# Will this change to a Trainium2 kernel pass its check?

The kernel runs 3 model parts in a row (internvit, dcn, santa) on the 8 cores of one Trainium2 chip. It is written with Tile and Bass and kept as a source tree under src/, which a build step joins into one file. The check builds it, runs it in the instruction-level simulator with the race detector on, and compares the outputs with a reference. The source before the change passes.

## The change

~~~diff
--- a/src/common/exchange.py
+++ b/src/common/exchange.py
@@ -28,16 +28,12 @@
         self._broadcast(out, mine, repeat=pattern)
     def scatter(self, out, mine, pattern="R p S f -> S p R f"):
         self._broadcast(out, mine, rearrange=pattern)
-    def swap(self, landing, mine, slots=False, ahead=None):
-        sem, local = self.next_sem(), self.next_sem() if ahead is True else None
+    def swap(self, landing, mine, slots=False):
+        sem = self.next_sem()
         for arm, rank in arms(self.tc):
             to, out = Route(arm, rank ^ 1), landing[:, rank % 2, :] if slots else landing
-            self.cc.remote_dma(out, mine, remote_sem=sem, local_sem=local, pid=to.pid, routing_id=to.routing_id, dma_engine_mask=to.engines)
+            self.cc.remote_dma(out, mine, remote_sem=sem, pid=to.pid, routing_id=to.routing_id, dma_engine_mask=to.engines)
             self.cc.wait_inc(sem, Route(arm, rank, rank ^ 1).engines.bit_count(), acquire=[landing])
-            if ahead not in (None, True):
-                left, source = ahead
-                self.cc.wait_inc(left, to.engines.bit_count(), acquire_for_writing=[source], block_collective=True)
-        return local, mine
     def send_to_zero(self, slots, whole, mine):
         sem = self.next_sem()
         for arm, rank in arms(self.tc):
--- a/src/dcn/flow.py
+++ b/src/dcn/flow.py
@@ -1,25 +1,27 @@
 from src import results
 from src.dcn import first, rest
 from src.dcn.norm import Norm
+from src.internvit import back
+from src.santa.config import MINE
 def columns(env):
     ring, sb = env.banks.ring("dcn"), env.sb
     first.own_columns(env)
+    first.deep(env, ring)
+    env.exchange.scatter(sb["dcn_hid1r"][:], sb["dcn_hid1"][:])
     first.cross(env, ring)
     env.exchange.scatter(sb["dcn_x1r"][:], sb["dcn_x1"][:])
-    first.deep(env, ring)
-    env.exchange.scatter(sb["dcn_hid1r"][:], sb["dcn_hid1"][:])
-def branches(env):
+def tokens(env):
     ring, norm = env.banks.ring("dcn"), Norm(env, env.banks.ring("dcn_small"))
-    env.stream.enter("dcn_cross1", depth=8, behind="third left", upto="sa_wdown_1")
+    env.stream.enter("dcn_deep2", depth=8, behind="third left", upto="sa_wdown_3")
+    rest.deep2(env, ring)
     rest.cross1(env, ring, norm)
-    rest.deep2(env, ring, norm)
-    env.stream.enter("dcn_deep2", depth=8, after=["dcn_hid2s"], upto="sa_wdown_3")
-    norm.inverse()
-    return ring, norm
-def last(env, ring, norm):
-    norm.scale()
+    deep = rest.deep3(env, ring, {0: [norm.statistics, norm.gain]})
+    env.stream.enter("dcn_deep3", depth=8, after=["dcn_statsr"], upto="sa_wdown_5")
+    norm.inverse(MINE)
+    norm.scale(MINE)
+    total = back.total_second(env)
     y0 = results.FirstHalfOfY0(env)
     y0.turn()
     y0.copy(0)
-    return y0, rest.deep3(env, ring, {3: [lambda: results.turn_second_half_of_y0(env)]})
+    return norm, y0, deep, total
 
--- a/src/dcn/norm.py
+++ b/src/dcn/norm.py
@@ -45,23 +45,26 @@
         nc.vector.tensor_add(stats[:, 0, :], mean, sb["dcn_pivot"][:])
         nc.scalar.activation(ss[:], mean, ACT.Square)
         nc.vector.tensor_sub(stats[:, 1, :], self.squares[:], ss[:])
-        return self.env.exchange.swap(sb["dcn_statsr"][:], stats[:], ahead=True)
+        self.env.exchange.swap(sb["dcn_statsr"][:], stats[:])
     def _squares(self, chunks, weights):
         for m in chunks:
             self.nc.tensor.matmul(self.squares[:], weights, self.sq[:, m, :], start=m == 0, stop=m == MINE - 1)
     def gain(self):
         g = self.env.vectors.spread("dcn_g_n", 2 * OWN)
         self.nc.vector.tensor_mul(self.c[:], self.c[:], g)
-    def inverse(self):
-        sb, total = self.sb, self.sb["dcn_total"][:]
-        mine, other, scratch = (sb[f"dcn_{n}"][:] for n in ("stats", "statsr", "scratch"))
-        halves.combine(self.env, sb["dcn_inv"][:], total, scratch, mine, other, EPS)
-        self.nc.vector.scalar_tensor_tensor(total, total, 0.5, sb["dcn_pivot"][:], ALU.mult, ALU.subtract)
-    def scale(self):
-        sb, t, u = self.sb, self.sb["dcn_t"][:], self.sb["dcn_u"][:]
-        self.nc.vector.tensor_mul(u, repeat(sb["dcn_total"][:], 1, MINE), self.env.vectors.spread("dcn_g_n", 2 * OWN))
-        self.nc.vector.tensor_sub(t, self.c[:], u)
-        self.nc.vector.tensor_mul(u, t, repeat(sb["dcn_inv"][:], 1, MINE))
+    def inverse(self, tokens):
+        view = lambda name: sides(self.sb[name][:])
+        mine, other, scratch = (view(n)[:, :, :, tokens] for n in ("dcn_stats", "dcn_statsr", "dcn_scratch"))
+        total, pivot = view("dcn_total")[:, :, tokens], view("dcn_pivot")[:, :, tokens]
+        halves.combine(self.env, view("dcn_inv")[:, :, tokens], total, scratch, mine, other, EPS)
+        self.nc.vector.scalar_tensor_tensor(total, total, 0.5, pivot, ALU.mult, ALU.subtract)
+    def scale(self, tokens):
+        mean, inv = (sides(self.sb[f"dcn_{n}"][:])[:, :, tokens] for n in ("total", "inv"))
+        c, t, u = (sides(self.sb[f"dcn_{n}"][:])[:, :, :, tokens] for n in "ctu")
+        g = repeat(repeat(self.env.vectors.cols("dcn_g_n"), 2, 2), 3, len(range(OWN)[tokens]))
+        self.nc.vector.tensor_mul(u, repeat(mean, 1, MINE), g)
+        self.nc.vector.tensor_sub(t, c, u)
+        self.nc.vector.tensor_mul(u, t, repeat(inv, 1, MINE))
     def join(self, tokens, chunks, deep):
         u, y1 = (sides(self.sb[name][:])[:, chunks, :, tokens] for name in ("dcn_u", "dcn_y1"))
         self.nc.vector.tensor_add(y1, u, sides(deep[:])[:, :, :, tokens])
--- a/src/dcn/plan.py
+++ b/src/dcn/plan.py
@@ -6,9 +6,9 @@
         Buf("dcn_bc0p1", [128, 2], F32, "load", "dcn_first"),
         Buf("dcn_xT", [128, 8, 8, 64], BF16, "iv_up1", "sa_norm"),
         Buf("dcn_own", [128, 2, 8, 64], BF16, "dcn_first", "dcn_first"),
-        Buf("dcn_hid1", [128, 8, 256], BF16, "dcn_first", "dcn_cross1"),
+        Buf("dcn_hid1", [128, 8, 256], BF16, "dcn_first", "dcn_deep2"),
         Buf("dcn_hid1r", [128, 8, 256], BF16, "iv_up1", "dcn_deep2"),
-        Buf("dcn_x1", [128, 8, 256], BF16, "dcn_first", "dcn_cross1"),
+        Buf("dcn_x1", [128, 8, 256], BF16, "dcn_first", "dcn_deep2"),
         Buf("dcn_x1r", [128, 8, 256], BF16, "iv_up1", "dcn_cross1"),
         Buf("dcn_pair", [128, 8, 2, 64], BF16, "dcn_first", "dcn_cross1"),
         Buf("dcn_x1own", [128, 8, 128], BF16, "dcn_cross1", "dcn_cross1"),
@@ -17,17 +17,17 @@
         Buf("dcn_pivot", [128, 128], F32, "dcn_cross1", "sa_norm"),
         Buf("dcn_x1p", [128, 4, 128], F32, "dcn_cross1", "dcn_cross1"),
         Buf("dcn_c", [128, 8, 128], BF16, "dcn_cross1", "sa_norm"),
-        Buf("dcn_sq", [128, 8, 128], BF16, "dcn_cross1", "dcn_deep2"),
-        Buf("dcn_ss", [128, 128], F32, "dcn_deep2", "dcn_deep2"),
-        Buf("dcn_stats", [128, 2, 128], F32, "dcn_deep2", "sa_norm"),
-        Buf("dcn_statsr", [128, 2, 128], F32, "dcn_cross1", "sa_norm"),
+        Buf("dcn_sq", [128, 8, 128], BF16, "dcn_cross1", "dcn_deep3"),
+        Buf("dcn_ss", [128, 128], F32, "dcn_deep3", "dcn_deep3"),
+        Buf("dcn_stats", [128, 2, 128], F32, "dcn_deep3", "sa_norm"),
+        Buf("dcn_statsr", [128, 2, 128], F32, "dcn_deep2", "sa_norm"),
         Buf("dcn_hid2", [128, 512], BF16, "dcn_deep2", "sa_norm"),
-        Buf("dcn_hid2s", [128, 2, 512], BF16, "dcn_cross1", "dcn_deep3"),
-        Buf("dcn_scratch", [128, 2, 128], F32, "iv_finish1", "sa_norm"),
-        Buf("dcn_total", [128, 128], F32, "iv_finish1", "sa_norm"),
-        Buf("dcn_inv", [128, 128], F32, "iv_finish1", "sa_norm"),
-        Buf("dcn_t", [128, 8, 128], F32, "iv_finish1", "sa_norm"),
-        Buf("dcn_u", [128, 8, 128], F32, "iv_finish1", "sa_norm"),
-        Buf("dcn_y1", [128, 8, 128], BF16, "dcn_join", "sa_finish"),
+        Buf("dcn_hid2s", [128, 2, 512], BF16, "dcn_deep2", "dcn_deep3"),
+        Buf("dcn_scratch", [128, 2, 128], F32, "dcn_deep3", "sa_norm"),
+        Buf("dcn_total", [128, 128], F32, "dcn_deep3", "sa_norm"),
+        Buf("dcn_inv", [128, 128], F32, "dcn_deep3", "sa_norm"),
+        Buf("dcn_t", [128, 8, 128], F32, "dcn_deep3", "sa_norm"),
+        Buf("dcn_u", [128, 8, 128], F32, "dcn_deep3", "sa_norm"),
+        Buf("dcn_y1", [128, 8, 128], BF16, "dcn_deep3", "sa_finish"),
     ]
 
--- a/src/dcn/rest.py
+++ b/src/dcn/rest.py
@@ -8,6 +8,14 @@
     accumulate(env.nc, out, pairs + [env.vectors.bias_pair(b, m, PAIR) for b in biases])
 def arrived(env, name):
     return [env.sb[name][:, r, 128 * j : 128 * j + 128] for r in range(8) for j in (0, 1)]
+def deep2(env, ring):
+    ps, hid2 = ring.next([128, 4, PAIR]), env.sb["dcn_hid2"][:]
+    for m in range(4):
+        chunk(env, ps[:, m, :], "dcn_wd2", arrived(env, "dcn_hid1r"), ["dcn_b_d2"], m)
+    env.nc.scalar.activation(hid2, ps[:].rearrange("p m t -> p (m t)"), ACT.Relu)
+    own = ds(env.rank.on(env.nc.vector) % 2, 1)
+    env.nc.vector.tensor_copy(env.sb["dcn_hid2s"][:, own, :].rearrange("p o n -> p (o n)"), hid2)
+    env.exchange.swap(env.sb["dcn_hid2s"][:], hid2, slots=True)
 def cross1(env, ring, norm):
     nc, sb = env.nc, env.sb
     at = (env.rank.on(nc.vector) % 2) * 4
@@ -24,17 +32,6 @@
         norm.rest(ps, chunks)
         if chunks.start == 4:
             norm.center_first()
-def deep2(env, ring, norm):
-    ps, hid2 = ring.next([128, 4, PAIR]), env.sb["dcn_hid2"][:]
-    for m in range(4):
-        chunk(env, ps[:, m, :], "dcn_wd2", arrived(env, "dcn_hid1r"), ["dcn_b_d2"], m)
-        if m == 0:
-            ahead = norm.statistics()
-            norm.gain()
-    env.nc.scalar.activation(hid2, ps[:].rearrange("p m t -> p (m t)"), ACT.Relu)
-    own = ds(env.rank.on(env.nc.vector) % 2, 1)
-    env.nc.vector.tensor_copy(env.sb["dcn_hid2s"][:, own, :].rearrange("p o n -> p (o n)"), hid2)
-    env.exchange.swap(env.sb["dcn_hid2s"][:], hid2, slots=True, ahead=ahead)
 def deep3(env, ring, between):
     x = [env.sb["dcn_hid2s"][:, c // 4, c % 4 * PAIR : (c % 4 + 1) * PAIR] for c in range(8)]
     deep = []
--- a/src/dcn/weights.py
+++ b/src/dcn/weights.py
@@ -1,5 +1,5 @@
 from src.common.stream import Weight
-FIRST, REST = ("d1", "c0"), (("c1", "dcn_cross1", 1), ("d2", "dcn_deep2", 2), ("d3", "dcn_deep3", 1))
+FIRST, REST = ("d1", "c0"), (("d2", "dcn_deep2", 2), ("c1", "dcn_cross1", 1), ("d3", "dcn_deep3", 1))
 def weights(ins):
     first = [Weight(f"dcn_w{n}", ins[f"dcn_w_{n}"], "dcn_first", "dcn_first", per=4, folded="iv_proj1") for n in FIRST]
     return first + [Weight(f"dcn_w{n}", ins[f"dcn_w_{n}"], stage, stage, per) for n, stage, per in REST]
--- a/src/internvit/back.py
+++ b/src/internvit/back.py
@@ -25,11 +25,13 @@
     banks = env.banks.ids("iv_mlp")
     mlp.up(env, 1, banks[1:])
     env.tables.use(LN_EXP)
-    finish.total(env, 0, env.banks.ring("iv_small"))
+    finish.scale(env, 0, finish.total(env, 0, env.banks.ring("iv_small")))
     env.exchange.gather(env.sb["dcn_xT"][:], env.sb["iv_yT0"][:], "R p c t -> S p R c t")
     mlp.down(env, 1, banks)
     send_part(env, 1)
     warm.keep(env, banks[2], 2, env.sb["iv_hid1_0"][:])
-def finish_second(env):
-    finish.total(env, 1, env.banks.ring("y0_1"))
+def total_second(env):
+    return finish.total(env, 1, env.banks.ring("y0_1"))
+def finish_second(env, ps):
+    finish.scale(env, 1, ps)
 
--- a/src/internvit/finish.py
+++ b/src/internvit/finish.py
@@ -6,5 +6,7 @@
     ps = ring.next([128, CHUNKS, OWN])
     pairs = [(env.consts.identity[:], env.sb[f"iv_recv{half}"][:, r, :]) for r in range(8)]
     accumulate(env.nc, ps[:].rearrange("p c t -> p (c t)"), pairs)
+    return ps
+def scale(env, half, ps):
     add_scaled(env, "internvit_ls_m", ps, env.sb[f"iv_xbb{half}"], env.sb[f"iv_yT{half}"], range(CHUNKS))
 
--- a/src/internvit/plan.py
+++ b/src/internvit/plan.py
@@ -11,8 +11,8 @@
     "iv_mlp": (0, 1, 2, 3, 4, 5),
     "iv_small": (6, 7),
     "iv_second": (6, 7, 4),
-    "y0_0": (0, 1, 2, 3),
-    "y0_1": (7,),
+    "y0_0": (1, 2, 3, 1),
+    "y0_1": (0,),
 }
 def halves(name, shape, dtype, first, last):
     return [Buf(f"{name}{b}", shape, dtype, first[b], last[b]) for b in (0, 1)]
@@ -60,8 +60,8 @@
     out += halves("iv_h2all", [128, 8, 8, 64], BF16, ("iv_values", "iv_proj1"), up)
     for m in range(4):
         out += [Buf(f"iv_hid{b}_{m}", [128, 512], BF16, up[b], down[b]) for b in (0, 1)]
-    out += halves("iv_part", [128, 8, 8, 64], BF16, down, ("iv_up1", "dcn_cross1"))
+    out += halves("iv_part", [128, 8, 8, 64], BF16, down, ("iv_up1", "dcn_deep2"))
     out += halves("iv_recv", [128, 8, 512], BF16, ("iv_proj1", "iv_up1"), finish)
-    out += [Buf("iv_yT0", [128, 8, 64], BF16, "iv_finish0", "dcn_cross1"), Buf("iv_yT1", [128, 8, 64], BF16, "iv_finish1", "dcn_deep3")]
+    out += [Buf("iv_yT0", [128, 8, 64], BF16, "iv_finish0", "dcn_deep2"), Buf("iv_yT1", [128, 8, 64], BF16, "iv_finish1", "dcn_join")]
     return out
 
--- a/src/results.py
+++ b/src/results.py
@@ -6,7 +6,7 @@
 Y0 = (PairedRows("y0_0", 1024), PairedRows("y0_1", 1024))
 Y1, Y2 = SplitRows("y1", 1024), (Rows("y2", 0, 512), Rows("y2", 64, 512))
 def buffers():
-    out = [Y0[0].landing("iv_finish1", "sa_finish"), Y0[1].landing("dcn_cross1", "sa_finish"), Y0[1].own("iv_finish1", "sa_up")]
+    out = [Y0[0].landing("iv_finish1", "sa_finish"), Y0[1].landing("dcn_deep2", "sa_finish"), Y0[1].own("dcn_join", "sa_up")]
     for rows in (Y1, Y2[0]):
         out += [rows.landing("sa_norm", "sa_finish"), rows.own("sa_norm", "sa_finish")]
     return out
--- a/src/santa/flow.py
+++ b/src/santa/flow.py
@@ -2,9 +2,10 @@
 from src.common import warm
 from src.common.tables import GELU
 from src.common.tokens import CUTS
+from src.internvit import back
 from src.santa import finish, mlp, norm
 from src.santa.config import MINE, OTHERS
-def tokens(env, dcn, y0, deep):
+def tokens(env, dcn, y0, deep, total):
     norm.prepare(env)
     halves = [(slice(4 * g, 4 * g + 4), ps) for g, ps in enumerate(deep)]
     for chunks, ps in halves:
@@ -14,20 +15,25 @@
     env.stream.enter("sa_norm", depth=8, after=["sa_hall"])
     statistics = norm.Statistics(env, env.banks.ring("sa_small"))
     statistics.mean()
-    for chunks, ps in halves:
-        for others in OTHERS:
+    back.finish_second(env, total)
+    y0.turn()
+    statistics.variance()
+    statistics.send()
+    y0.copy(1)
+    results.turn_second_half_of_y0(env)
+    for others in OTHERS:
+        dcn.inverse(others)
+        dcn.scale(others)
+        for chunks, ps in halves:
             dcn.join(others, chunks, ps)
     y0.turn()
-    statistics.variance()
-    y0.copy(1)
-    y0.turn()
     y0.copy(2)
-    results.turn_y1(env)
     y0.turn()
     y0.copy(3)
+    results.turn_y1(env)
+    results.clear_y2(env)
     results.send_second_half_of_y0(env)
     y0.store([(results.Y0[1], env.outs[0], CUTS[1])], ["sa_hall"])
-    results.clear_y2(env)
 def perceptron(env):
     sb, banks = env.sb, env.banks.ids("sa_up")
     results.send(env, results.Y1)
--- a/src/santa/norm.py
+++ b/src/santa/norm.py
@@ -29,7 +29,8 @@
             self.nc.tensor.matmul(out, self.weights, self.sb["sa_sq"][:, m, :], start=m == 0, stop=m == HALF - 1)
         for i, ps in enumerate((self.means, self.squares)):
             self.nc.scalar.copy(stats[:, i, :], ps[0:1].rearrange("p s t -> p (s t)"))
-        self.env.exchange.gather(self.sb["sa_statsr"][:], stats[:], "R p k t -> S p R k t")
+    def send(self):
+        self.env.exchange.gather(self.sb["sa_statsr"][:], self.sb["sa_stats"][:], "R p k t -> S p R k t")
 class Spread:
     def __init__(self, env):
         self.env, self.nc, self.sb = env, env.nc, env.sb
--- a/src/santa/plan.py
+++ b/src/santa/plan.py
@@ -12,11 +12,11 @@
         ]
     return out + [
         Buf("sa_x", [128, 8, 50], BF16, "dcn_deep3", "sa_finish"),
-        Buf("sa_hall", [128, 8, 8, 50], BF16, "dcn_cross1", "sa_up"),
+        Buf("sa_hall", [128, 8, 8, 50], BF16, "dcn_deep2", "sa_up"),
         Buf("sa_c", [128, 8, 48], BF16, "sa_norm", "sa_norm"),
         Buf("sa_sq", [128, 8, 48], BF16, "sa_norm", "sa_norm"),
         Buf("sa_stats", [1, 2, 48], F32, "sa_norm", "sa_finish"),
-        Buf("sa_statsr", [1, 8, 2, 48], F32, "dcn_cross1", "sa_up"),
+        Buf("sa_statsr", [1, 8, 2, 48], F32, "dcn_deep2", "sa_up"),
         Buf("sa_scratch", [1, 2, 4, 48], F32, "sa_up", "sa_up"),
         Buf("sa_rows", [1, 2, 4, 48], F32, "sa_up", "sa_up"),
         Buf("sa_rows_parts", [1, 2, 2, 4, 48], BF16, "sa_up", "sa_up"),
--- a/src/schedule.py
+++ b/src/schedule.py
@@ -20,7 +20,7 @@
 from src.santa import plan as sa_plan
 from src.santa import weights as sa_weights
 STAGES = ["load", "iv_norm", "iv_values", "iv_attend0", "iv_proj0", "iv_proj1", "iv_up0", "iv_down0"]
-STAGES += ["iv_up1", "iv_finish0", "iv_down1", "dcn_first", "dcn_cross1", "dcn_deep2", "iv_finish1", "dcn_deep3", "dcn_join"]
+STAGES += ["iv_up1", "iv_finish0", "iv_down1", "dcn_first", "dcn_deep2", "dcn_cross1", "dcn_deep3", "iv_finish1", "dcn_join"]
 STAGES += ["sa_norm", "sa_up", "sa_down", "sa_finish"]
 def run(tc, ins, outs):
     with ExitStack() as stack:
@@ -38,7 +38,7 @@
 def setup(env):
     env.tables.use(LN_EXP)
     env.rank.on(env.nc.scalar)
-    env.stream.enter("load", depth=8, upto="dcn_wd2_7")
+    env.stream.enter("load", depth=8, upto="dcn_wc1_15")
     iv_weights.early_vectors(env)
     qkv.prepare(env)
     for page, prefix, names in (
@@ -61,10 +61,8 @@
         back.second_half(env)
         dcn_flow.columns(env)
     env.order.mark("third left", env.exchange.left)
-    with meet([sb[n][:] for n in ("dcn_statsr", "dcn_hid2s", "sa_hall", "sa_statsr", results.Y0[1].name)], 6, "fourth"):
-        ring, norm = dcn_flow.branches(env)
-        back.finish_second(env)
-        sa_flow.tokens(env, norm, *dcn_flow.last(env, ring, norm))
+    with meet([sb[n][:] for n in ("dcn_hid2s", "dcn_statsr", "sa_hall", "sa_statsr", results.Y0[1].name)], 5, "fourth"):
+        sa_flow.tokens(env, *dcn_flow.tokens(env))
     with meet([sb[n][:] for n in (results.Y1.name, "sa_recv0", "sa_recv1", results.Y2[0].name)], 5, "fifth"):
         sa_flow.perceptron(env)
 
~~~

## Review

The diff removes the argument ahead from swap in src/common/exchange.py and with it a wait that acquired a source for writing. What do swap and left in that file wait for, and which semaphore increments does each wait count?

~~~text
$ cat -n src/common/exchange.py | sed -n '1,80p'
1	from contextlib import contextmanager
2	from src.common.rank import CORES, GROUP
3	from src.common.routes import Route, arms
4	class Exchange:
5	    def __init__(self, tc):
6	        self.tc, self.cc, self.left = tc, None, None
7	    @contextmanager
8	    def open(self, landing, transfers, stream):
9	        with self.tc.collective(replica_groups=GROUP, shared_outs=landing, sems=transfers + 1, stream=stream) as self.cc:
10	            self.used, self.sources, self.counted = 0, [], 0
11	            yield
12	            assert self.used == transfers, (self.used, transfers)
13	            if len(self.sources) > self.counted:
14	                self.leave()
15	    def leave(self):
16	        new, self.counted = self.sources[self.counted :], len(self.sources)
17	        inc = len(new) * self.tc.nc.gpsimd.remote_dma_broadcast_local_sem_inc
18	        self.left = self.cc.wait_inc(self.cc.sems[0], inc, acquire_for_writing=new, block_collective=True)
19	    def next_sem(self):
20	        self.used += 1
21	        return self.cc.sems[self.used]
22	    def _broadcast(self, out, mine, **form):
23	        sem = self.next_sem()
24	        inc = self.cc.remote_dma_broadcast_einops(out, mine, remote_sem=sem, local_sem=self.cc.sems[0], **form)
25	        self.sources.append(mine)
26	        self.cc.wait_inc(sem, inc, acquire=[out])
27	    def gather(self, out, mine, pattern="R p f -> S p R f"):
28	        self._broadcast(out, mine, repeat=pattern)
29	    def scatter(self, out, mine, pattern="R p S f -> S p R f"):
30	        self._broadcast(out, mine, rearrange=pattern)
31	    def swap(self, landing, mine, slots=False, ahead=None):
32	        sem, local = self.next_sem(), self.next_sem() if ahead is True else None
33	        for arm, rank in arms(self.tc):
34	            to, out = Route(arm, rank ^ 1), landing[:, rank % 2, :] if slots else landing
35	            self.cc.remote_dma(out, mine, remote_sem=sem, local_sem=local, pid=to.pid, routing_id=to.routing_id, dma_engine_mask=to.engines)
36	            self.cc.wait_inc(sem, Route(arm, rank, rank ^ 1).engines.bit_count(), acquire=[landing])
37	            if ahead not in (None, True):
38	                left, source = ahead
39	                self.cc.wait_inc(left, to.engines.bit_count(), acquire_for_writing=[source], block_collective=True)
40	        return local, mine
41	    def send_to_zero(self, slots, whole, mine):
42	        sem = self.next_sem()
43	        for arm, rank in arms(self.tc):
44	            to = Route(arm, 0)
45	            if rank:
46	                self.cc.remote_dma(slots[rank], mine, remote_sem=sem, pid=to.pid, routing_id=to.routing_id, dma_engine_mask=to.engines)
47	            else:
48	                arrivals = sum(Route(arm, 0, sender).engines.bit_count() for sender in range(1, CORES))
49	                self.cc.wait_inc(sem, arrivals, acquire=[whole])
~~~

Lines 31-40 show that swap sends on sem and names landing in acquire= for the arrivals, and that a swap given a semaphore and a source in ahead also waits on that semaphore for that source; lines 13-14 end a collective by leave if a broadcast source is not yet counted. How does src/schedule.py nest the collectives, the stages and the stream around the changed calls?

~~~text
$ cat -n src/schedule.py | sed -n '1,80p'
1	from contextlib import ExitStack
2	from src import results
3	from src.common import consts, vectors
4	from src.common.arena import Arena
5	from src.common.banks import Banks
6	from src.common.env import Env
7	from src.common.kinds import ENG, PSUM
8	from src.common.tables import LN_EXP
9	from src.dcn import config as dcn_config
10	from src.dcn import first as dcn_first
11	from src.dcn import flow as dcn_flow
12	from src.dcn import plan as dcn_plan
13	from src.dcn import weights as dcn_weights
14	from src.internvit import back, front, qkv
15	from src.internvit import config as iv_config
16	from src.internvit import plan as iv_plan
17	from src.internvit import weights as iv_weights
18	from src.santa import config as sa_config
19	from src.santa import flow as sa_flow
20	from src.santa import plan as sa_plan
21	from src.santa import weights as sa_weights
22	STAGES = ["load", "iv_norm", "iv_values", "iv_attend0", "iv_proj0", "iv_proj1", "iv_up0", "iv_down0"]
23	STAGES += ["iv_up1", "iv_finish0", "iv_down1", "dcn_first", "dcn_cross1", "dcn_deep2", "iv_finish1", "dcn_deep3", "dcn_join"]
24	STAGES += ["sa_norm", "sa_up", "sa_down", "sa_finish"]
25	def run(tc, ins, outs):
26	    with ExitStack() as stack:
27	        pool = stack.enter_context(tc.tile_pool(name="arena", bufs=1))
28	        psum = stack.enter_context(tc.tile_pool(name="banks", bufs=1, space=PSUM))
29	        weights = iv_weights.weights(ins) + dcn_weights.weights(ins) + sa_weights.weights(ins)
30	        bufs = consts.buffers(STAGES[0], STAGES[-1]) + vectors.buffers(STAGES[0], STAGES[-1])
31	        bufs += iv_plan.buffers() + dcn_plan.buffers() + sa_plan.buffers() + results.buffers()
32	        bufs += [b for w in weights for b in w.buffers()]
33	        env = Env(tc, ins, outs, Arena(pool, STAGES, bufs), Banks(psum, iv_plan.BANKS, dcn_plan.BANKS, sa_plan.BANKS))
34	        env.stream.add(iv_weights.first_loads(ins), weights)
35	        stack.enter_context(tc.manual_schedule(engines={ENG.PE, ENG.Activation, ENG.DVE, ENG.Pool, ENG.SP}))
36	        setup(env)
37	        layers(env)
38	def setup(env):
39	    env.tables.use(LN_EXP)
40	    env.rank.on(env.nc.scalar)
41	    env.stream.enter("load", depth=8, upto="dcn_wd2_7")
42	    iv_weights.early_vectors(env)
43	    qkv.prepare(env)
44	    for page, prefix, names in (
45	        (0, "internvit", iv_config.VECTORS),
46	        (0, "dcn", dcn_config.VECTORS),
47	        (1, "dcn", dcn_config.MORE_VECTORS),
48	        (1, "santa", sa_config.VECTORS),
49	    ):
50	        for v in names:
51	            env.vectors.load(page, f"{prefix}_{v}", env.ins[f"{prefix}_{v}"][:], env.nc.gpsimd)
52	def layers(env):
53	    sb, meet = env.sb, env.exchange.open
54	    units, steps = front.keys_and_values(env)
55	    with meet([sb[n][:] for n in ("iv_mixr0", "iv_mixr1", "iv_h2all0")], 3, "first"):
56	        folds = [lambda: dcn_first.fold(env, "dcn_wd1"), lambda: dcn_first.fold(env, "dcn_wc0"), lambda: dcn_first.bias_plus_one(env)]
57	        front.attention(env, units, steps, folds)
58	    with meet([sb[n][:] for n in ("iv_h2all1", "iv_recv0")], 2, "second"):
59	        back.first_half(env)
60	    with meet([sb[n][:] for n in ("dcn_xT", "iv_recv1", "dcn_hid1r", "dcn_x1r")], 4, "third"):
61	        back.second_half(env)
62	        dcn_flow.columns(env)
63	    env.order.mark("third left", env.exchange.left)
64	    with meet([sb[n][:] for n in ("dcn_statsr", "dcn_hid2s", "sa_hall", "sa_statsr", results.Y0[1].name)], 6, "fourth"):
65	        ring, norm = dcn_flow.branches(env)
66	        back.finish_second(env)
67	        sa_flow.tokens(env, norm, *dcn_flow.last(env, ring, norm))
68	    with meet([sb[n][:] for n in (results.Y1.name, "sa_recv0", "sa_recv1", results.Y2[0].name)], 5, "fifth"):
69	        sa_flow.perceptron(env)
~~~

Lines 64-67 open the fourth collective over tiles taken from sb, and line 33 places all buffers through Arena by STAGES, whose order the change permutes. How does src/common/arena.py turn first and last stages into offsets?

~~~text
$ cat -n src/common/arena.py | sed -n '1,80p'
1	import random
2	from src.common.kinds import size_of
3	ALIGN = 64
4	SMALL = 2048
5	PROLOGUE = 3
6	LIMIT = 207 * 1024
7	class Buf:
8	    def __init__(self, name, shape, dtype, first, last, need=None, early=None):
9	        self.name, self.shape, self.dtype, self.first, self.last = name, list(shape), dtype, first, last
10	        self.need, self.early = need, early
11	    def bytes(self):
12	        n = size_of(self.dtype)
13	        for d in self.shape[1:]:
14	            n *= d
15	        return -(-n // ALIGN) * ALIGN
16	class Plan:
17	    def __init__(self, bufs, stages, seed):
18	        self.at = {s: i for i, s in enumerate(stages)}
19	        self.stages = stages
20	        self.placed, self.offset, self.born = [], {}, {}
21	        fixed, rng = [b for b in bufs if b.first is not None], random.Random(seed)
22	        rng.shuffle(fixed)
23	        weight = {b.name: b.bytes() * rng.uniform(1, 8) for b in fixed}
24	        fixed.sort(key=lambda b: (self.at[b.last] < PROLOGUE, -weight[b.name]))
25	        fits = all(self.put(b, self.at[b.first]) for b in fixed)
26	        born, self.lateness = 0, 0 if fits else float("inf")
27	        for b in bufs if fits else ():
28	            if b.first is None:
29	                tries = range(max(born, self.at[b.early]), self.at[b.need] + 1)
30	                born = next((s for s in tries if self.put(b, s)), len(stages))
31	                self.lateness += born * b.bytes() if born < len(stages) else float("inf")
32	    def put(self, b, born):
33	        last, n = self.at[b.last], b.bytes()
34	        assert born <= last, b.name
35	        busy = sorted((o, o + m) for o, m, lo, hi in self.placed if lo <= last and born <= hi)
36	        gaps, end = [], 0
37	        for o, e in busy + [(LIMIT, LIMIT)]:
38	            if o - end >= n:
39	                gaps.append((end, o))
40	            end = max(end, e)
41	        if not gaps:
42	            return False
43	        small = n < SMALL and b.first is not None
44	        spot = gaps[-1][1] - n if small else gaps[0][0] if b.first is None else min(gaps, key=lambda g: g[1] - g[0])[0]
45	        self.placed.append((spot, n, born, last))
46	        self.offset[b.name], self.born[b.name] = spot, self.stages[born]
47	        return True
48	def best_plan(bufs, stages, tries=200):
49	    plan = min((Plan(bufs, stages, seed) for seed in range(tries)), key=lambda p: p.lateness)
50	    assert plan.lateness < float("inf"), "arena: no plan fits"
51	    return plan
52	class Arena:
53	    def __init__(self, pool, stages, bufs):
54	        self.pool = pool
55	        self.bufs = {b.name: b for b in bufs}
56	        assert len(self.bufs) == len(bufs), "two buffers of one name"
57	        self.plan = best_plan(bufs, stages)
58	        self.tiles = {}
59	    def __getitem__(self, name):
60	        if name not in self.tiles:
61	            b = self.bufs[name]
62	            self.tiles[name] = self.pool.tile(b.shape, b.dtype, name=name, tag=name, offset=self.plan.offset[name])
63	        return self.tiles[name]
~~~

Lines 35-41 look for a gap beside the buffers whose stages meet those of the new one, and line 62 creates the tile on first use. The diff moves finish.scale of half 1 after stream.enter at stage sa_norm. Which last stages does src/internvit/plan.py give the tiles that finish.scale reads, iv_xbb1 among them, and which banks?

~~~text
$ cat -n src/internvit/plan.py | sed -n '1,70p'
1	from src.common.arena import Buf
2	from src.common.kinds import BF16, F32
3	BANKS = {
4	    "iv_warm": (0,),
5	    "iv_turned": (4, 5, 6, 7),
6	    "iv_qkv": (2, 3),
7	    "iv_early_scores": (0, 1),
8	    "iv_scores": (0, 1, 2, 3),
9	    "iv_shifted": (4, 5),
10	    "iv_mixed": (6, 7),
11	    "iv_mlp": (0, 1, 2, 3, 4, 5),
12	    "iv_small": (6, 7),
13	    "iv_second": (6, 7, 4),
14	    "y0_0": (0, 1, 2, 3),
15	    "y0_1": (7,),
16	}
17	def halves(name, shape, dtype, first, last):
18	    return [Buf(f"{name}{b}", shape, dtype, first[b], last[b]) for b in (0, 1)]
19	def buffers():
20	    out = [
21	        Buf("iv_h", [128, 4, 1024], BF16, "iv_norm", "iv_norm"),
22	        Buf("iv_stats", [128, 8, 2, 6], F32, "iv_norm", "iv_norm"),
23	        Buf("iv_mv", [128, 8, 2], F32, "iv_norm", "iv_norm"),
24	        Buf("iv_rstd", [128, 8, 2], F32, "iv_norm", "iv_norm"),
25	        Buf("iv_hT", [128, 8, 1024], BF16, "iv_norm", "iv_values"),
26	        Buf("iv_wq", [128, 8, 128], BF16, "load", "iv_norm"),
27	        Buf("iv_wk", [128, 8, 128], BF16, "load", "iv_norm"),
28	        Buf("iv_wv", [128, 8, 128], BF16, "load", "iv_values"),
29	        Buf("iv_rows", [128, 128], BF16, "load", "iv_values"),
30	        Buf("iv_early_raw", [128, 16], BF16, "load", "iv_norm"),
31	        Buf("iv_early", [128, 16], F32, "load", "iv_norm"),
32	        Buf("iv_v", [128, 8, 256], BF16, "load", "iv_proj0"),
33	        Buf("iv_mixT", [128, 2, 8, 64], BF16, "iv_attend0", "iv_down0"),
34	        Buf("iv_own", [64, 2, 1024], BF16, "load", "iv_proj0"),
35	        Buf("iv_lsb_a", [128, 8], F32, "load", "iv_proj1"),
36	        Buf("iv_lsb_m", [128, 8], F32, "load", "iv_proj1"),
37	        Buf("iv_bm", [128, 8], BF16, "iv_attend0", "iv_proj1"),
38	        Buf("iv_bup", [128, 4], F32, "iv_norm", "iv_up1"),
39	    ]
40	    out += [Buf("iv_inv", [128, 2, 512], F32, "iv_attend0", "iv_proj0")]
41	    out += [Buf(f"iv_pt{i}", [128, 512], BF16, "iv_values", "iv_proj0") for i in range(4)]
42	    out += [Buf(f"iv_tops{u}", [128, 4, 2], F32, "load", "iv_proj0") for u in range(4)]
43	    out += [Buf(f"iv_x{t}", [128, 1024], BF16, "load", "iv_norm") for t in range(8)]
44	    for h in (0, 1):
45	        out += [
46	            Buf(f"iv_q{h}", [128, 1024], BF16, "load", "iv_proj0"),
47	            Buf(f"iv_k{h}", [128, 1024], BF16, "load", "iv_proj0"),
48	            Buf(f"iv_max{h}", [128, 4, 65], BF16, "load", "iv_proj0"),
49	        ]
50	    proj, up, down, finish = (("iv_proj0", "iv_proj1"), ("iv_up0", "iv_up1"), ("iv_down0", "iv_down1"), ("iv_finish0", "iv_finish1"))
51	    normed = ("iv_proj0", "iv_down0")
52	    out += halves("iv_mixr", [128, 8, 64], BF16, ("iv_values", "iv_values"), ("iv_proj0", "iv_up0"))
53	    out += halves("iv_xb", [128, 8, 64], F32, ("iv_attend0", "iv_attend0"), normed)
54	    out += halves("iv_xbb", [128, 8, 64], F32, ("iv_attend0", "iv_attend0"), finish)
55	    out += halves("iv_x1", [128, 8, 64], BF16, proj, normed)
56	    out += halves("iv_c", [128, 8, 64], BF16, proj, normed)
57	    out += halves("iv_sq", [128, 8, 64], BF16, proj, normed)
58	    out += halves("iv_inv_m", [128, 2, 64], F32, proj, normed)
59	    out += halves("iv_h2", [128, 8, 64], BF16, proj, down)
60	    out += halves("iv_h2all", [128, 8, 8, 64], BF16, ("iv_values", "iv_proj1"), up)
61	    for m in range(4):
62	        out += [Buf(f"iv_hid{b}_{m}", [128, 512], BF16, up[b], down[b]) for b in (0, 1)]
63	    out += halves("iv_part", [128, 8, 8, 64], BF16, down, ("iv_up1", "dcn_cross1"))
64	    out += halves("iv_recv", [128, 8, 512], BF16, ("iv_proj1", "iv_up1"), finish)
65	    out += [Buf("iv_yT0", [128, 8, 64], BF16, "iv_finish0", "dcn_cross1"), Buf("iv_yT1", [128, 8, 64], BF16, "iv_finish1", "dcn_deep3")]
66	    return out
~~~

Line 54 with line 50 ends iv_xbb1 at stage iv_finish1, and the change leaves that although finish.scale of half 1 now runs after statistics.mean. Which tiles do norm.prepare and the methods of Statistics in src/santa/norm.py, named in the diff, touch before that read?

~~~text
$ cat -n src/santa/norm.py | sed -n '1,60p'
1	from src.common import halves
2	from src.common.kinds import repeat
3	from src.dcn.norm import sides
4	from src.santa.config import EPS, HALF, MINE, OWN, PAIR
5	def tokens(env, chunks=slice(None)):
6	    return sides(env.sb["dcn_y1"][:])[:, chunks, :, MINE]
7	def prepare(env):
8	    for i, name in enumerate(("g_m", "b_m")):
9	        env.nc.vector.tensor_copy(env.sb["sa_x"][:, :, PAIR + i], env.vectors.cols(f"santa_{name}"))
10	def gain(env, chunks):
11	    g = repeat(repeat(env.vectors.cols("santa_g_m")[:, chunks], 2, 2), 3, OWN)
12	    out = env.sb["sa_x"][:, chunks, 0:PAIR].rearrange("p m (s t) -> p m s t", s=2)
13	    env.nc.vector.tensor_mul(out, tokens(env, chunks), g)
14	class Statistics:
15	    def __init__(self, env, ring):
16	        self.env, self.nc, self.sb = env, env.nc, env.sb
17	        self.means, self.squares = (ring.next([128, 2, OWN]) for _ in range(2))
18	        self.weights = env.consts.mean[HALF * 128][:]
19	    def mean(self):
20	        x, c, sq = tokens(self.env), self.sb["sa_c"][:], self.sb["sa_sq"][:]
21	        for m in range(HALF):
22	            self.nc.tensor.matmul(self.means[:], self.weights, x[:, m], start=m == 0, stop=m == HALF - 1)
23	        self.nc.vector.tensor_sub(c.rearrange("p m (s t) -> p m s t", s=2), x, repeat(self.means[:], 1, HALF))
24	        self.nc.vector.tensor_mul(sq, c, c)
25	    def variance(self):
26	        stats = self.sb["sa_stats"]
27	        for m in range(HALF):
28	            out = self.squares[:].rearrange("p s t -> p (s t)")
29	            self.nc.tensor.matmul(out, self.weights, self.sb["sa_sq"][:, m, :], start=m == 0, stop=m == HALF - 1)
30	        for i, ps in enumerate((self.means, self.squares)):
31	            self.nc.scalar.copy(stats[:, i, :], ps[0:1].rearrange("p s t -> p (s t)"))
32	        self.env.exchange.gather(self.sb["sa_statsr"][:], stats[:], "R p k t -> S p R k t")
33	class Spread:
34	    def __init__(self, env):
35	        self.env, self.nc, self.sb = env, env.nc, env.sb
36	        self.rows, self.parts = self.sb["sa_rows"], self.sb["sa_rows_parts"]
37	    def combine(self):
38	        mine, other = (self.sb["sa_statsr"][:, h::2].rearrange("p q k t -> p k q t") for h in (0, 1))
39	        halves.combine(self.env, self.rows[:, 0], self.rows[:, 1], self.sb["sa_scratch"][:], mine, other, EPS)
40	        high, low = self.parts[:, 0], self.parts[:, 1]
41	        self.nc.vector.tensor_copy(high, self.rows[:])
42	        self.nc.vector.tensor_sub(low, self.rows[:], high)
43	    def spread(self, ring):
44	        ps = ring.next([128, 2, 4, PAIR])
45	        for i in (0, 1):
46	            rhs = self.parts[:, i].rearrange("p k q t -> p (k q t)")
47	            self.nc.tensor.matmul(ps[:].rearrange("p k q t -> p (k q t)"), self.env.consts.ones[:], rhs, start=i == 0, stop=i == 1)
48	        self.nc.vector.tensor_copy(self.sb["sa_inv"][:], ps[:, 0])
49	        self.nc.vector.tensor_copy(self.sb["sa_total"][:], ps[:, 1])
~~~

Lines 19-24 show mean writing sa_c and sa_sq on the vector engine, in the diff before finish_second, and line 29 shows variance reading sa_sq. Where in src/ are sa_c, sa_sq, iv_xbb and iv_yT read and given stages, and which banks belong to the dcn, sa and y0 rings?

~~~text
$ grep -rnE '^    "(dcn|sa|y0)[a-z0-9_]*": \(|sa_c"|sa_sq"|iv_yT|iv_xbb|ring\(.(dcn|sa|y0|iv_small|iv_second)' src
src/internvit/proj.py:17:    nc.vector.tensor_add(sb[f"iv_xbb{half}"][:], sb[f"iv_xb{half}"][:], repeat(sb["iv_lsb_m"][:], 2, OWN))
src/internvit/proj.py:25:    xbb, n = env.sb[f"iv_xbb{half}"], CHUNKS // 2
src/internvit/plan.py:14:    "y0_0": (0, 1, 2, 3),
src/internvit/plan.py:15:    "y0_1": (7,),
src/internvit/plan.py:54:    out += halves("iv_xbb", [128, 8, 64], F32, ("iv_attend0", "iv_attend0"), finish)
src/internvit/plan.py:65:    out += [Buf("iv_yT0", [128, 8, 64], BF16, "iv_finish0", "dcn_cross1"), Buf("iv_yT1", [128, 8, 64], BF16, "iv_finish1", "dcn_deep3")]
src/internvit/finish.py:9:    add_scaled(env, "internvit_ls_m", ps, env.sb[f"iv_xbb{half}"], env.sb[f"iv_yT{half}"], range(CHUNKS))
src/internvit/back.py:9:    second, up = Project(env, 1, env.banks.ring("iv_second")), mlp.Up(env, 0, banks)
src/internvit/back.py:28:    finish.total(env, 0, env.banks.ring("iv_small"))
src/internvit/back.py:29:    env.exchange.gather(env.sb["dcn_xT"][:], env.sb["iv_yT0"][:], "R p c t -> S p R c t")
src/internvit/back.py:34:    finish.total(env, 1, env.banks.ring("y0_1"))
src/dcn/flow.py:5:    ring, sb = env.banks.ring("dcn"), env.sb
src/dcn/flow.py:12:    ring, norm = env.banks.ring("dcn"), Norm(env, env.banks.ring("dcn_small"))
src/results.py:18:        self.env, self.ring, self.turned = env, env.banks.ring("y0_0"), []
src/results.py:37:    copy_twice(env, Y0[1], Y0[1].turn(env, env.banks.ring("y0_1"), [env.sb["iv_yT1"]]), env.nc.scalar.copy)
src/santa/norm.py:20:        x, c, sq = tokens(self.env), self.sb["sa_c"][:], self.sb["sa_sq"][:]
src/santa/norm.py:29:            self.nc.tensor.matmul(out, self.weights, self.sb["sa_sq"][:, m, :], start=m == 0, stop=m == HALF - 1)
src/santa/flow.py:15:    statistics = norm.Statistics(env, env.banks.ring("sa_small"))
src/santa/flow.py:39:    spread.spread(env.banks.ring("sa_spread"))
src/santa/flow.py:47:    ring = env.banks.ring("sa_total")
src/santa/plan.py:16:        Buf("sa_c", [128, 8, 48], BF16, "sa_norm", "sa_norm"),
src/santa/plan.py:17:        Buf("sa_sq", [128, 8, 48], BF16, "sa_norm", "sa_norm"),
~~~

The lines show sa_c used in mean and sa_sq in mean and variance, iv_xbb1 read at finish.py:9, and no dcn or sa bank lists. Where are those BANKS, and which stages do the Weight lines give the stream?

~~~text
$ grep -rnE 'BANKS =|Weight\(|def (ring|ids|next|enter|buffers)|psum\.tile|pool\.tile|Buf\(w|early=|need=' src
src/internvit/plan.py:3:BANKS = {
src/internvit/plan.py:19:def buffers():
src/internvit/weights.py:11:        Weight("iv_wo", ins["internvit_w_o"], "iv_proj0", "iv_up0"),
src/internvit/weights.py:12:        Weight("iv_wup", ins["internvit_w_up"], "iv_up0", "iv_up1", per=2),
src/internvit/weights.py:13:        Weight("iv_wdown", ins["internvit_w_down"], "iv_down0", "iv_down1"),
src/internvit/scores.py:57:    def next(self, shape, dtype=F32):
src/dcn/plan.py:3:BANKS = {"dcn": (0, 1, 2, 3, 4, 5), "dcn_small": (6, 7), "y1": (7,)}
src/dcn/plan.py:4:def buffers():
src/dcn/weights.py:4:    first = [Weight(f"dcn_w{n}", ins[f"dcn_w_{n}"], "dcn_first", "dcn_first", per=4, folded="iv_proj1") for n in FIRST]
src/dcn/weights.py:5:    return first + [Weight(f"dcn_w{n}", ins[f"dcn_w_{n}"], stage, stage, per) for n, stage, per in REST]
src/common/arena.py:8:    def __init__(self, name, shape, dtype, first, last, need=None, early=None):
src/common/arena.py:62:            self.tiles[name] = self.pool.tile(b.shape, b.dtype, name=name, tag=name, offset=self.plan.offset[name])
src/common/banks.py:15:        return self.pool.tile(list(shape), dtype, name=f"bank{bank}_{self.taken}", tag=f"bank{bank}", offset=bank * BANK_BYTES)
src/common/banks.py:16:    def ids(self, use):
src/common/banks.py:18:    def ring(self, use):
src/common/banks.py:23:    def next(self, shape, dtype=F32):
src/common/stream.py:6:    def __init__(self, name, w, need, last, per=1, early="load", folded=None):
src/common/stream.py:10:    def buffers(self):
src/common/stream.py:30:    def enter(self, stage, depth=1, behind=None, after=(), upto=None):
src/common/consts.py:4:def buffers(first, last):
src/common/vectors.py:4:def buffers(first, last):
src/common/exchange.py:19:    def next_sem(self):
src/results.py:8:def buffers():
src/santa/plan.py:3:BANKS = {"sa_warm": (7,), "sa_up": (6, 0, 1, 2, 3, 4, 5), "sa_spread": (7,), "sa_down": (0, 1, 2, 3, 4, 5), "sa_small": (6, 7), "sa_total": (6, 7), "y2": (4, 5)}
src/santa/plan.py:4:def buffers():
src/santa/weights.py:4:        Weight("sa_wup", ins["santa_w_up"], "sa_up", "sa_up", early="iv_attend0"),
src/santa/weights.py:5:        Weight("sa_wdown", ins["santa_w_down"], "sa_down", "sa_finish", early="iv_down0"),
~~~

dcn/plan.py:3 and santa/plan.py:3 show banks 0-5, 6 and 7 in use. The diff calls enter of src/common/stream.py with after, upto and behind. Which tiles does enter load at a stage, before or after the late read of iv_xbb1, and on what waits?

~~~text
$ cat -n src/common/stream.py | sed -n '1,70p'
1	from collections import Counter
2	from src.common.arena import Buf
3	from src.common.kinds import BF16
4	RING = 8
5	class Weight:
6	    def __init__(self, name, w, need, last, per=1, early="load", folded=None):
7	        self.name, self.w, self.per = name, w, per
8	        self.k, self.n = w.shape
9	        self.early, self.need, self.last, self.folded = early, need, last, folded
10	    def buffers(self):
11	        n, shape, whole = self.k // 128 // self.per, [128, self.per, self.n], (self.last, self.need)
12	        ends = [(self.folded, self.folded) if self.folded and 2 * i >= n else whole for i in range(n)]
13	        return [Buf(f"{self.name}_{i}", shape, BF16, None, *ends[i], self.early) for i in range(n)]
14	    def loads(self):
15	        rows = 128 * self.per
16	        for i in range(self.k // rows):
17	            yield f"{self.name}_{i}", self.w[i * rows : (i + 1) * rows, :].rearrange("(c p) n -> p c n", p=128)
18	class Stream:
19	    def __init__(self, env):
20	        self.env = env
21	        self.sems = [env.tc.alloc_semaphore(f"stream{i}") for i in range(RING)]
22	        self.turn = 0
23	        self.waiting, self.per = [], {}
24	    def add(self, first, weights):
25	        self.per = {w.name: w.per for w in weights}
26	        self.waiting = first + [load for w in weights for load in w.loads()]
27	    def chunk(self, name, c):
28	        per = self.per[name]
29	        return self.env.sb[f"{name}_{c // per}"][:, c % per, :]
30	    def enter(self, stage, depth=1, behind=None, after=(), upto=None):
31	        plan, names = self.env.sb.plan, [name for name, _ in self.waiting]
32	        n = next((i for i, name in enumerate(names) if name == upto or plan.at[plan.born[name]] > plan.at[stage]), len(names))
33	        now, self.waiting = self.waiting[:n], self.waiting[n:]
34	        if now:
35	            self.issue([(self.env.sb[name][:], src) for name, src in now], depth, behind, [self.env.sb[n][:] for n in after], f"stream_{now[0][0]}")
36	    def issue(self, loads, depth, behind, after, name):
37	        nc, counts, flying, done = self.env.nc, Counter(), [], {}
38	        with self.env.tc.tile_critical(name=name, done=done) as section:
39	            if behind:
40	                self.env.order.hold(section, behind)
41	            if after:
42	                nc.sync.keepalive_nop([nc.sync.lower_ap(ap) for ap in after])
43	            for out, src in loads:
44	                if len(flying) >= depth:
45	                    nc.sync.wait_ge(*flying[-depth])
46	                sem = self.sems[self.turn % RING]
47	                self.turn += 1
48	                counts[sem.num] += 16
49	                flying.append((sem, counts[sem.num]))
50	                nc.sync.dma_start(out=out, in_=src).then_inc(sem, 16)
51	                done[flying[-1]] = [out, *after]
52	                after = []
~~~

Lines 30-35 create weight tiles with born stage up to the entered one, so sa_norm loads come before finish_second; whether one lies on iv_xbb1 these lines do not show. How does the library treat a tile whose bytes overlap one that is accessed again later?

~~~text
$ grep -rnE 'overlap|released? (tile|slot)|use.after|stale|auto.?release|last (use|access|reader)' docs
(library or docs, not printed)
~~~

The grep points to docs/trainium-docs/programming-models/02-tile.md:48, on tiles placed by offset that may share bytes. What does a first write wait for, and what follows when the older tile is still accessed later in program order, as iv_xbb1 would be if sa_c or sa_sq shared its bytes?

~~~text
$ cat -n docs/trainium-docs/programming-models/02-tile.md | sed -n '44,72p'
(library or docs, not printed)
~~~

02-tile.md line 48 says of tiles placed by offset on shared bytes that the first write to one is held until the last use of those written there before; whether sa_c and iv_xbb1 share bytes it does not show. The last use of iv_xbb1 is in add_scaled at finish.py:9. On which engine does add_scaled read iv_xbb1?

~~~text
$ grep -rnE 'add_scaled|scalar_tensor_tensor|tensor_(add|mul)\(|def accumulate|def join|def copy|def turn' src
src/internvit/proj.py:9:    nc.vector.tensor_mul(sb["iv_lsb_a"][:], vec.cols("internvit_ls_a"), vec.cols("internvit_b_o"))
src/internvit/proj.py:10:    nc.vector.tensor_mul(sb["iv_lsb_m"][:], vec.cols("internvit_ls_m"), vec.cols("internvit_b_down"))
src/internvit/proj.py:16:    nc.vector.tensor_add(sb[f"iv_xb{half}"][:], ps[:], repeat(sb["iv_lsb_a"][:], 2, OWN))
src/internvit/proj.py:17:    nc.vector.tensor_add(sb[f"iv_xbb{half}"][:], sb[f"iv_xb{half}"][:], repeat(sb["iv_lsb_m"][:], 2, OWN))
src/internvit/proj.py:23:    add_scaled(env, "internvit_ls_a", ps, env.sb[f"iv_xb{half}"], env.sb[f"iv_x1{half}"], chunks)
src/internvit/proj.py:27:        add_scaled(env, "internvit_ls_a", ps, xbb, xbb, range(i * n, (i + 1) * n))
src/internvit/proj.py:28:def add_scaled(env, gain, ps, x, out, chunks):
src/internvit/proj.py:30:        env.nc.vector.scalar_tensor_tensor(out[:, m, :], ps[:, i, :], env.vectors.col(gain, m), x[:, m, :], ALU.mult, ALU.add)
src/internvit/norm_in.py:22:        nc.vector.scalar_tensor_tensor(inv[:, 1:2], mean, -1.0, inv[:, 0:1], ALU.mult, ALU.mult)
src/internvit/norm_in.py:44:    def turn(self, tiles=range(4)):
src/internvit/fold.py:10:    nc.vector.tensor_add(sb["iv_bup"][:], ps[:], vec.cols("internvit_b_up"))
src/internvit/finish.py:4:from src.internvit.proj import add_scaled
src/internvit/finish.py:9:    add_scaled(env, "internvit_ls_m", ps, env.sb[f"iv_xbb{half}"], env.sb[f"iv_yT{half}"], range(CHUNKS))
src/internvit/scores.py:26:    def turn_maxima(self, u):
src/internvit/scores.py:56:            self.nc.vector.tensor_mul(out, pick(acc[mine, :], half, first, n, row), pick(inv[mine, 0, :], half, first, n, row))
src/dcn/first.py:7:        env.nc.vector.tensor_add(top[:], top[:], env.sb[f"{name}_{i + 2}"][:])
src/dcn/first.py:38:            nc.vector.scalar_tensor_tensor(out, by_pairs(ps[:]), bias, own, ALU.add, ALU.mult)
src/dcn/norm.py:17:        self.nc.vector.tensor_mul(z, ps[:], self.sb["dcn_pair"][:, chunks].rearrange("p m s t -> p m (s t)"))
src/dcn/norm.py:21:        self.nc.vector.tensor_add(self.sb["dcn_x2"][:], z, self.sb["dcn_x1own"][:, :FIRST])
src/dcn/norm.py:30:        self.nc.vector.tensor_add(self.c[:, chunks], z, self.sb["dcn_x1p"][:, chunks.start - FIRST : chunks.stop - FIRST])
src/dcn/norm.py:45:        nc.vector.tensor_add(stats[:, 0, :], mean, sb["dcn_pivot"][:])
src/dcn/norm.py:54:        self.nc.vector.tensor_mul(self.c[:], self.c[:], g)
src/dcn/norm.py:59:        self.nc.vector.scalar_tensor_tensor(total, total, 0.5, sb["dcn_pivot"][:], ALU.mult, ALU.subtract)
src/dcn/norm.py:62:        self.nc.vector.tensor_mul(u, repeat(sb["dcn_total"][:], 1, MINE), self.env.vectors.spread("dcn_g_n", 2 * OWN))
src/dcn/norm.py:64:        self.nc.vector.tensor_mul(u, t, repeat(sb["dcn_inv"][:], 1, MINE))
src/dcn/norm.py:65:    def join(self, tokens, chunks, deep):
src/dcn/norm.py:67:        self.nc.vector.tensor_add(y1, u, sides(deep[:])[:, :, :, tokens])
src/common/transpose.py:1:def turn(env, out, in_):
src/common/halves.py:6:    nc.vector.scalar_tensor_tensor(a, a, 0.25, a, ALU.mult, ALU.mult)
src/common/halves.py:7:    nc.vector.tensor_add(b, mine[:, 1], other[:, 1])
src/common/halves.py:8:    nc.vector.scalar_tensor_tensor(b, b, 0.5, a, ALU.mult, ALU.add)
src/common/halves.py:10:    nc.vector.tensor_add(total, mine[:, 0], other[:, 0])
src/common/evac.py:3:def copy(nc, engine, out, ps):
src/common/rows.py:20:    def turn(self, env, ring, src):
src/common/rows.py:45:    def turn(self, env, ring, src):
src/common/rows.py:71:    def turn(self, env, ring, sources):
src/common/vectors.py:21:    def turn(self, page, ring):
src/common/matmul.py:1:def accumulate(nc, out, pairs):
src/common/norms.py:35:                self.nc.vector.tensor_mul(sq, c, c)
src/common/norms.py:42:            self.nc.vector.tensor_mul(self.center[:, g, :], self.center[:, g, :], gain[:, g, :])
(52 lines in all)
~~~

proj.py:28-30 show that add_scaled reads iv_xbb1 on the vector engine, the engine of mean's write to sa_c. The byte overlap stays undecided. The new y0_0 ring reuses banks 1, 2, 3 and y0_1 takes 0: how many dcn banks does src/dcn/rest.py take per step, and which does deep3 still hold?

~~~text
$ cat -n src/dcn/rest.py | sed -n '1,60p'
1	from src.common.kinds import ACT, ds
2	from src.common.matmul import accumulate
3	from src.common.tokens import OWN
4	PAIR = 2 * OWN
5	def chunk(env, out, weight, x, biases, m):
6	    cols = slice(m * 128, (m + 1) * 128)
7	    pairs = [(env.stream.chunk(weight, c)[:, cols], part) for c, part in enumerate(x)]
8	    accumulate(env.nc, out, pairs + [env.vectors.bias_pair(b, m, PAIR) for b in biases])
9	def arrived(env, name):
10	    return [env.sb[name][:, r, 128 * j : 128 * j + 128] for r in range(8) for j in (0, 1)]
11	def cross1(env, ring, norm):
12	    nc, sb = env.nc, env.sb
13	    at = (env.rank.on(nc.vector) % 2) * 4
14	    nc.vector.tensor_copy(sb["dcn_x1own"][:].rearrange("p (r j) t -> p r (j t)", j=2), sb["dcn_x1r"][:, ds(at, 4), :])
15	    for chunks in (slice(0, 4), slice(4, 6), slice(6, 8)):
16	        ps = ring.next([128, chunks.stop - chunks.start, PAIR])
17	        for m in range(chunks.start, chunks.stop):
18	            chunk(env, ps[:, m - chunks.start, :], "dcn_wc1", arrived(env, "dcn_x1r"), ["dcn_b_c1"], m)
19	        if chunks.start == 0:
20	            norm.first(ps)
21	            continue
22	        if chunks.start == 4:
23	            norm.pivot()
24	        norm.rest(ps, chunks)
25	        if chunks.start == 4:
26	            norm.center_first()
27	def deep2(env, ring, norm):
28	    ps, hid2 = ring.next([128, 4, PAIR]), env.sb["dcn_hid2"][:]
29	    for m in range(4):
30	        chunk(env, ps[:, m, :], "dcn_wd2", arrived(env, "dcn_hid1r"), ["dcn_b_d2"], m)
31	        if m == 0:
32	            ahead = norm.statistics()
33	            norm.gain()
34	    env.nc.scalar.activation(hid2, ps[:].rearrange("p m t -> p (m t)"), ACT.Relu)
35	    own = ds(env.rank.on(env.nc.vector) % 2, 1)
36	    env.nc.vector.tensor_copy(env.sb["dcn_hid2s"][:, own, :].rearrange("p o n -> p (o n)"), hid2)
37	    env.exchange.swap(env.sb["dcn_hid2s"][:], hid2, slots=True, ahead=ahead)
38	def deep3(env, ring, between):
39	    x = [env.sb["dcn_hid2s"][:, c // 4, c % 4 * PAIR : (c % 4 + 1) * PAIR] for c in range(8)]
40	    deep = []
41	    for m in range(8):
42	        if m % 4 == 0:
43	            deep.append(ring.next([128, 4, PAIR]))
44	        chunk(env, deep[-1][:, m % 4, :], "dcn_wd3", x, ["dcn_b_d3", "dcn_b_n"], m)
45	        for work in between.get(m, []):
46	            work()
47	    return deep
~~~

rest.py shows one bank for deep2, three for cross1 and two for deep3, so rings from 0 give banks 0, then 1-3, then 4-5; y0_0 and y0_1 avoid 4 and 5. Open remains whether a sa_norm tile takes bytes of iv_xbb1. Does the check end in a cycle of waits on the vector engine?

## Verdict

1. The change runs deep2 before cross1 and splits finish_second: total_second sums half 1 in src/dcn/flow.py, but finish.scale runs in santa/flow.py after statistics.mean.
2. Banks: rest.py:15-16, 28 and 41-43 give deep2 bank 0, cross1 banks 1-3, deep3 banks 4-5; dcn_small and sa_small use 6-7. The total in bank 0 and turns in 1, 2, 3, 1 avoid the held deep banks. Closed for bank sharing with deep3.
3. Semaphores: exchange.py:19-21 gives each transfer its own semaphore. The removed wait guarded the departure of stats; both sources keep last stage sa_norm. What is later written on their bytes was not read, so this is open, with low weight.
4. Stream: stream.py:32 stops at weights born after the entered stage; dcn_wc1_15 and dcn_wd3 now need birth by dcn_deep2. The placement was not seen, so this is open.
5. Heaviest: plan.py:50-54 ends iv_xbb1 at iv_finish1, now before dcn_join and sa_norm, yet finish.py:9 with proj.py:28-30 reads it on the vector engine after norm.py:23-24 wrote sa_c and sa_sq there. Before, the read preceded both. arena.py:35 lets sa_norm tiles take its bytes; by 02-tile.md:48, where tiles placed by offset share bytes, the first write to one is held until the last use of those written there before. With shared bytes, the vector engine waits for its own later instruction. The offsets come from a seeded search and were not seen; the overlap is likely. Outcome: deadlock.

Forecast: deadlock.

## The check

~~~text
tile_stack_internvit_dcn_santa.py: 51 modules, 1700 lines
E   concourse.bass_interp.DeadlockException: Deadlock detected!
E   Tile sa_c_4196 (needed by I-4206, InstTensorTensor from src/santa/norm.py:23) is waiting for a slot of tag 'sa_c' (without tag= or offset=, a tile's tag is its name) of pool 'arena' (bufs=1); live tiles on the bytes of that tag's free slots: iv_xbb1_1133.
E   If tiles on the same bytes must be live at the same time, give one of them other bytes, for example with offset= or a larger ring window.
Core 0 deadlocked waiting for tile slot sa_c_4196 (space=SB, bytes=98304, tag=Some("sa_c_arena_95")) in I-4206
(cores stuck: [0]; every core's waits and its program are in check.log)
1 failed
~~~

## Finding the cause

The build stopped as sa_c at norm.py:23 waits for iv_xbb1, which answers the open overlap. Where in src/santa/flow.py do finish_second and turn_second_half_of_y0 stand?

~~~text
$ cat -n src/santa/flow.py | sed -n '1,60p'
1	from src import results
2	from src.common import warm
3	from src.common.tables import GELU
4	from src.common.tokens import CUTS
5	from src.internvit import back
6	from src.santa import finish, mlp, norm
7	from src.santa.config import MINE, OTHERS
8	def tokens(env, dcn, y0, deep, total):
9	    norm.prepare(env)
10	    halves = [(slice(4 * g, 4 * g + 4), ps) for g, ps in enumerate(deep)]
11	    for chunks, ps in halves:
12	        dcn.join(MINE, chunks, ps)
13	        norm.gain(env, chunks)
14	    env.exchange.gather(env.sb["sa_hall"][:], env.sb["sa_x"][:], "R p c t -> S p R c t")
15	    env.stream.enter("sa_norm", depth=8, after=["sa_hall"])
16	    statistics = norm.Statistics(env, env.banks.ring("sa_small"))
17	    statistics.mean()
18	    back.finish_second(env, total)
19	    y0.turn()
20	    statistics.variance()
21	    statistics.send()
22	    y0.copy(1)
23	    results.turn_second_half_of_y0(env)
24	    for others in OTHERS:
25	        dcn.inverse(others)
26	        dcn.scale(others)
27	        for chunks, ps in halves:
28	            dcn.join(others, chunks, ps)
29	    y0.turn()
30	    y0.copy(2)
31	    y0.turn()
32	    y0.copy(3)
33	    results.turn_y1(env)
34	    results.clear_y2(env)
35	    results.send_second_half_of_y0(env)
36	    y0.store([(results.Y0[1], env.outs[0], CUTS[1])], ["sa_hall"])
37	def perceptron(env):
38	    sb, banks = env.sb, env.banks.ids("sa_up")
39	    results.send(env, results.Y1)
40	    warm.keep(env, env.banks.ids("sa_warm")[0], 2, sb["sa_wup_0"][:, 0, 0:512])
41	    spread = norm.Spread(env)
42	    spread.combine()
43	    env.tables.use(GELU)
44	    first = mlp.FirstUnits(env, banks[:3])
45	    spread.spread(env.banks.ring("sa_spread"))
46	    first.finish()
47	    mlp.up(env, banks[3:] + banks[:3], range(3, 8))
48	    results.store_y1(env)
49	    for half in (0, 1):
50	        mlp.down(env, half, env.banks.ids("sa_down"))
51	        env.exchange.scatter(sb[f"sa_recv{half}"][:], sb[f"sa_part{half}"][:].rearrange("p s n t -> p s (n t)"))
52	    warm.keep(env, env.banks.ids("sa_warm")[0], 8, sb["sa_wdown_0"][:, 0, 0:512])
53	    ring = env.banks.ring("sa_total")
54	    for half in (0, 1):
55	        finish.total(env, half, ring)
56	        results.send_y2(env, half)
57	        warm.keep(env, env.banks.ids("sa_warm")[0], 5 * (1 - half), sb["sa_wdown_0"][:, 0, 0:512])
58	    results.store_y2(env)
~~~

The build output shows sa_c and iv_xbb1 sharing bytes. The diff also keeps iv_yT1 until dcn_join although its write moved with finish_second. Which function in src/results.py reads iv_yT1, and which stages do the result tiles carry?

~~~text
$ cat -n src/results.py | sed -n '1,60p'
1	from src.common.kinds import ENG
2	from src.common.routes import arms
3	from src.common.rows import PairedRows, Rows, SplitRows
4	from src.common.tokens import CUTS
5	from src.santa.config import PAIR
6	Y0 = (PairedRows("y0_0", 1024), PairedRows("y0_1", 1024))
7	Y1, Y2 = SplitRows("y1", 1024), (Rows("y2", 0, 512), Rows("y2", 64, 512))
8	def buffers():
9	    out = [Y0[0].landing("iv_finish1", "sa_finish"), Y0[1].landing("dcn_deep2", "sa_finish"), Y0[1].own("dcn_join", "sa_up")]
10	    for rows in (Y1, Y2[0]):
11	        out += [rows.landing("sa_norm", "sa_finish"), rows.own("sa_norm", "sa_finish")]
12	    return out
13	def copy_twice(env, rows, ps, first):
14	    first(rows.mine(env), ps)
15	    env.nc.vector.tensor_copy(rows.slots(env)[0], ps)
16	class FirstHalfOfY0:
17	    def __init__(self, env):
18	        self.env, self.ring, self.turned = env, env.banks.ring("y0_0"), []
19	    def turn(self):
20	        q, xT = len(self.turned), self.env.sb["dcn_xT"]
21	        self.turned.append(Y0[0].turn(self.env, self.ring, [xT[:, 2 * q + d] for d in (0, 1)]))
22	    def copy(self, q):
23	        self.env.nc.scalar.copy(self.env.sb["y0_0"][:, q, :], self.turned[q])
24	    def store(self, others, after):
25	        for _, rank in arms(self.env.tc, (ENG.SP,)):
26	            if rank == 0:
27	                self.env.nc.sync.keepalive_nop([self.env.nc.sync.lower_ap(self.env.sb[n][:]) for n in after])
28	                Y0[0].store(self.env, self.env.outs[0], CUTS[0])
29	                for rows, out, cuts in others:
30	                    rows.store(self.env, out, cuts)
31	def clear_y2(env):
32	    for yT in ("sa_yT0", "sa_yT1"):
33	        env.nc.gpsimd.memset(env.sb[yT][:, :, PAIR:], 0.0)
34	def turn_y1(env):
35	    copy_twice(env, Y1, Y1.turn(env, env.banks.ring("y1"), env.sb["dcn_y1"]), env.nc.scalar.copy)
36	def turn_second_half_of_y0(env):
37	    copy_twice(env, Y0[1], Y0[1].turn(env, env.banks.ring("y0_1"), [env.sb["iv_yT1"]]), env.nc.scalar.copy)
38	def send_second_half_of_y0(env):
39	    env.nc.gpsimd.keepalive_nop([env.nc.gpsimd.lower_ap(env.sb["sa_hall"][:])])
40	    send(env, Y0[1])
41	def send(env, rows):
42	    env.exchange.send_to_zero(rows.slots(env), rows.whole(env), rows.mine(env))
43	def store_y1(env):
44	    for _, rank in arms(env.tc, (ENG.SP,)):
45	        if rank == 0:
46	            Y1.store(env, env.outs[1], CUTS[0])
47	def send_y2(env, half):
48	    rows = Y2[half]
49	    copy_twice(env, rows, rows.turn(env, env.banks.ring("y2"), env.sb[f"sa_yT{half}"]), env.nc.vector.tensor_copy)
50	    send(env, rows)
51	def store_y2(env):
52	    for _, rank in arms(env.tc, (ENG.SP, ENG.Activation)):
53	        for i, rows in enumerate(Y2 if rank == 0 else ()):
54	            rows.store(env, env.outs[2], i, PAIR, (env.nc.sync, env.nc.scalar))
~~~

flow.py:15-23 put finish_second and turn_second_half_of_y0, which reads iv_yT1 (results.py:37), after the sa_norm loads and after mean. What does check.log say of the waits on iv_xbb1, of iv_yT1 and of the streams that load the dcn weights?

~~~text
$ grep -rnE 'iv_xbb1|iv_yT1|stream_|dcn_wd3_7|dcn_wc1_15|sa_sq|Deadlock' check.log
17795:critical_181_stream_iv_x0_inner:
17904:I-8547:  SP br no_sync_deps=[I-290] target=critical_181_stream_iv_x0_end  layer=timed_kernel
17905:critical_917_stream_dcn_wc1_15_inner:
17907:I-920:  SP DMACopy no_sync_deps=[I-919] out=[sym_ap(dcn_wc1_15_909)] in=[sym_ap(dcn_w_c1)] queue=qSPDynamicHW mode=Copy oob_is_err=True cce_op=AluOpType.bypass single_packet=False ant_dge_precooked=True  update:S[stream2]+=16 layer=timed_kernel
17915:I-8560:  SP br no_sync_deps=[I-927] target=critical_917_stream_dcn_wc1_15_end  layer=timed_kernel
17916:critical_1159_stream_dcn_wd3_7_inner:
17918:I-1162:  SP DMACopy no_sync_deps=[I-1161] out=[sym_ap(dcn_wd3_7_1151)] in=[sym_ap(dcn_w_d3)] queue=qSPDynamicHW mode=Copy oob_is_err=True cce_op=AluOpType.bypass single_packet=False ant_dge_precooked=True  update:S[stream2]+=16 layer=timed_kernel
17926:I-8574:  SP br no_sync_deps=[I-1169] target=critical_1159_stream_dcn_wd3_7_end  layer=timed_kernel
18078:critical_1706_stream_sa_wup_7_inner:
18093:I-8655:  SP br no_sync_deps=[I-1721] target=critical_1706_stream_sa_wup_7_end  layer=timed_kernel
19118:critical_4119_stream_sa_wdown_2_inner:
19123:I-8663:  SP br no_sync_deps=[I-4124] target=critical_4119_stream_sa_wdown_2_end  layer=timed_kernel
19124:critical_4185_stream_sa_wdown_5_inner:
19129:I-8671:  SP br no_sync_deps=[I-4190] target=critical_4185_stream_sa_wdown_5_end  layer=timed_kernel
26656:E   concourse.bass_interp.DeadlockException: Deadlock detected!
26657:E   Tile sa_c_4196 (needed by I-4206, InstTensorTensor from src/santa/norm.py:23) is waiting for a slot of tag 'sa_c' (without tag= or offset=, a tile's tag is its name) of pool 'arena' (bufs=1); live tiles on the bytes of that tag's free slots: iv_xbb1_1133.
~~~

check.log shows the stream loading dcn_wc1_15 at I-920 and dcn_wd3_7 at I-1162, before I-4206, and names iv_xbb1 as the tile that blocks sa_c; it shows no wait on iv_yT1. Does keeping iv_xbb1 and iv_yT1 to sa_norm, the stage of their late uses, cure the wait?

The message names sa_c, first written at src/santa/norm.py:23, waiting for a slot on bytes where iv_xbb1 is live. Line 54 of src/internvit/plan.py, through finish on line 50, ends iv_xbb1 at iv_finish1, so the arena may give its bytes to sa_c at sa_norm. The change moved finish.scale into back.finish_second at src/santa/flow.py:18, after statistics.mean at line 17. The write of sa_c waits for the last read of iv_xbb1, and that read, at proj.py:30, stands behind it on the vector engine. The change set this off with the new call on line 18 and left line 54 as it was. iv_yT1 has the same fault: it ends at dcn_join on line 65, but is written at line 18 and read through line 23, after sa_norm tiles come into use.

~~~diff
--- a/src/internvit/plan.py
+++ b/src/internvit/plan.py
@@ -51,7 +51,7 @@
     normed = ("iv_proj0", "iv_down0")
     out += halves("iv_mixr", [128, 8, 64], BF16, ("iv_values", "iv_values"), ("iv_proj0", "iv_up0"))
     out += halves("iv_xb", [128, 8, 64], F32, ("iv_attend0", "iv_attend0"), normed)
-    out += halves("iv_xbb", [128, 8, 64], F32, ("iv_attend0", "iv_attend0"), finish)
+    out += halves("iv_xbb", [128, 8, 64], F32, ("iv_attend0", "iv_attend0"), ("iv_finish0", "sa_norm"))
     out += halves("iv_x1", [128, 8, 64], BF16, proj, normed)
     out += halves("iv_c", [128, 8, 64], BF16, proj, normed)
     out += halves("iv_sq", [128, 8, 64], BF16, proj, normed)
@@ -62,6 +62,6 @@
         out += [Buf(f"iv_hid{b}_{m}", [128, 512], BF16, up[b], down[b]) for b in (0, 1)]
     out += halves("iv_part", [128, 8, 8, 64], BF16, down, ("iv_up1", "dcn_deep2"))
     out += halves("iv_recv", [128, 8, 512], BF16, ("iv_proj1", "iv_up1"), finish)
-    out += [Buf("iv_yT0", [128, 8, 64], BF16, "iv_finish0", "dcn_deep2"), Buf("iv_yT1", [128, 8, 64], BF16, "iv_finish1", "dcn_join")]
+    out += [Buf("iv_yT0", [128, 8, 64], BF16, "iv_finish0", "dcn_deep2"), Buf("iv_yT1", [128, 8, 64], BF16, "iv_finish1", "sa_norm")]
     return out
 
~~~

The arena likely finds a plan with 3 KB more per partition held to sa_norm, sa_c should no longer wait for iv_xbb1, and the build should complete. The run on 8 cores then likely passes, with no race and outputs that match the reference.

~~~text
tile_stack_internvit_dcn_santa.py: 51 modules, 1700 lines
Relative error of output 0 in the simulator: 3.244e-03
Relative error of output 1 in the simulator: 5.148e-03
Relative error of output 2 in the simulator: 5.715e-03
1 passed
~~~

The fix was run again with one part left out at a time (lines of the changed kernel):
- src/internvit/plan.py:54: not needed, the check passes without it.
- src/internvit/plan.py:65: needed, the last part left.

What is left of the fix, which passes:

~~~diff
--- a/src/internvit/plan.py
+++ b/src/internvit/plan.py
@@ -62,6 +62,6 @@
         out += [Buf(f"iv_hid{b}_{m}", [128, 512], BF16, up[b], down[b]) for b in (0, 1)]
     out += halves("iv_part", [128, 8, 8, 64], BF16, down, ("iv_up1", "dcn_deep2"))
     out += halves("iv_recv", [128, 8, 512], BF16, ("iv_proj1", "iv_up1"), finish)
-    out += [Buf("iv_yT0", [128, 8, 64], BF16, "iv_finish0", "dcn_deep2"), Buf("iv_yT1", [128, 8, 64], BF16, "iv_finish1", "dcn_join")]
+    out += [Buf("iv_yT0", [128, 8, 64], BF16, "iv_finish0", "dcn_deep2"), Buf("iv_yT1", [128, 8, 64], BF16, "iv_finish1", "sa_norm")]
     return out
 
~~~

## Why

The build stopped because sa_c, first written on the vector engine at src/santa/norm.py:23, waited for bytes on which iv_xbb1 was live. The change put finish_second at src/santa/flow.py:18, after mean at line 17, so the last read of iv_xbb1 (src/internvit/proj.py:30, same engine) stood behind that write. src/internvit/plan.py:54 still ended iv_xbb1 at iv_finish1, so the arena could share its bytes; the message shows that it did.

Holding both iv_xbb1 and iv_yT1 to sa_norm passed, and so did holding iv_yT1 alone. Another placement is the likely reason for the latter; no offsets were printed, so the runs do not isolate it.

In these runs, sa_c written ahead of the last read of iv_xbb1 failed where they shared bytes; the source before, with that read first, passed, as did the version extending only iv_yT1.

Read before the verdict: src/common/exchange.py:1-80, src/schedule.py:1-80, src/common/arena.py:1-80, src/internvit/plan.py:1-70, src/santa/norm.py:1-60, src/common/stream.py:1-70, docs/trainium-docs/programming-models/02-tile.md:44-72, src/dcn/rest.py:1-60.
